# Will this change to a Trainium2 kernel pass its check?

The kernel runs 3 model parts in a row (t5enc, olmod, granited) on the 8 cores of one Trainium2 chip. It is written with Tile and Bass and kept as a source tree under src/, which a build step joins into one file. The check builds it, runs it in the instruction-level simulator with the race detector on, and compares the outputs with a reference. The source before the change passes.

## The change

~~~diff
--- a/src/olmod/config.py
+++ b/src/olmod/config.py
@@ -19,8 +19,8 @@
 NT = 4
 NR = NG // NT
 NEG = -(2.0**100)
-AHEAD = 2
-WARM_B, WARM_D = 12, 5
+AHEAD = 1
+WARM_D = 5
 def input_shard_spec():
     cols, own, cache = (None, EVERY), (EVERY,), (None, EVERY, None, None)
     return {
--- a/src/olmod/inputs.py
+++ b/src/olmod/inputs.py
@@ -9,8 +9,8 @@
     weights = [("w", lambda name=name: _projection(k, name)) for name in ("w_q", "w_k", "w_v")]
     keys, values = ([(which, lambda which=which, g=g: _cache(k, which, g)) for g in range(NG)] for which in "kv")
     mlp = [("mlp", lambda n=n: _mlp(k, n)) for n in range(4)]
-    units = [*weights, *keys[:-2], *values[:AHEAD], *keys[-2:], *values[AHEAD:], ("out", lambda: _out(k)), *mlp]
-    units += [("down", lambda: _down(k)), ("down", lambda: _last_down(k))]
+    units = [*weights, *keys[:-2], *values[:AHEAD], *keys[-2:], *values[AHEAD:], ("out", lambda: _out(k)), *mlp[:3]]
+    units += [("down", lambda: _down(k)), mlp[3], ("down", lambda: _last_down(k))]
     return LoadList(k.stream, k.name, units, PIECE)
 def _projection(k, name):
     k.wqkv.append(k.sb("wqkv", [P, DC, NL], BF16))
--- a/src/olmod/plan.py
+++ b/src/olmod/plan.py
@@ -5,23 +5,23 @@
 def _pages(span):
     return [span.at + PAGE * g for g in range(span.size // PAGE)]
 _KEYS = _pages(L) + _pages(K) + _pages(D)
-_VALUES = [G.at, M.at + 8192] + _KEYS[:-AHEAD]
+_VALUES = [M.at + 8192] + _KEYS[:-AHEAD]
 assert len(_KEYS) == len(_VALUES) == NG
 PLACES = {
     "wqkv": places(8192, I.at, N.at, M.at),
     "k": places(PAGE, *_KEYS),
     "v": places(PAGE, *_VALUES),
-    "kt": place(F.at, PAGE, 6),
+    "kt": places(PAGE, *_pages(I), *_pages(N), M.at, M.at + PAGE),
     "wo": place(I.at, 8192),
     "z_mine": place(I.at + PAGE, PAGE),
-    "gate": places(8192, F.at, F.at + 16384, L.at, K.at),
-    "up": places(8192, F.at + 8192, M.at, L.at + 8192, K.at + 8192),
-    "down": place(A.at, 8192, 3),
-    "down_f": place(B.at, PAGE, 2),
-    "x1n": place(B.at + 2 * PAGE, PAGE),
-    "res": place(B.at + 3 * PAGE, 2048),
-    "y_rows": place(B.at + 3 * PAGE + 2048, 2048),
-    "sg": place(B.at + 4 * PAGE, PAGE),
+    "gate": places(8192, L.at, K.at, K.at + 16384, M.at),
+    "up": places(8192, L.at + 8192, K.at + 8192, D.at, F.at),
+    "down": place(A.at + 20480, 8192, 3),
+    "down_f": place(A.at, PAGE, 2),
+    "x1n": place(A.at + 2 * PAGE, PAGE),
+    "res": place(A.at + 3 * PAGE, 2048),
+    "y_rows": place(A.at + 3 * PAGE + 2048, 2048),
+    "sg": place(A.at + 4 * PAGE, PAGE),
     "xn": place(J.at, PAGE),
     "gains": place(S.end - 1024, 1024),
     "d_mine": place(E.at + 3072, 544),
--- a/src/olmod/stages.py
+++ b/src/olmod/stages.py
@@ -4,7 +4,7 @@
 from src.olmod.attention import (
     denominators, keys_transpose, mix_to_rows, open_scores, scores, softmax, transpose_weights, weighted_values,
 )
-from src.olmod.config import AHEAD, B, DC, FH, HC, NG, NL, NR, NT, WARM_B, WARM_D
+from src.olmod.config import AHEAD, B, DC, FH, HC, NG, NL, NR, NT, WARM_D
 from src.olmod.consts import build_gains, build_rotation
 from src.olmod.mlp import down, finish_down, gate_up, silu_product, sum_partials, transpose_hidden
 from src.olmod.oproj import first_residual, first_residual_rows, output_projection, residual_on_pe
@@ -50,7 +50,6 @@
             scores(k, g // NT - 1, kt)
     row_scales(k)
     scores(k, NR - 1, kt)
-    k.loads.take(2)
     softmax(k)
     idle("part 3")
     transpose_weights(k)
@@ -58,7 +57,7 @@
         weighted_values(k, g)
         if g == 3:
             denominators(k)
-        if g - AHEAD in (NT - 1, 2 * NT - 1):
+        if g - AHEAD in (NT - 1, 2 * NT - 1, NG - AHEAD - 1):
             k.loads.take()
     mix_to_rows(k)
     k.exchange.gather_rows(k.a_all, k.a_mine, B)
@@ -66,12 +65,12 @@
     ex = k.exchange
     build_gains(k)
     idle("small loads", "part 4", "part 5")
-    k.loads.take(2)
-    idle("first loads")
+    k.loads.take()
     output_projection(k)
     ex.gather_rows(k.b_all, k.b_mine, B)
     residual_on_pe(k)
-    warm_pe(k, WARM_B, k.zeros, ring="tp")
+    idle("part 1", "part 2")
+    k.loads.take(2)
     first_residual(k)
     idle("constants")
     k.nc.scalar.preload_act_table_set("silu_and_others")
@@ -81,6 +80,7 @@
     gate_up(k, 1, range(DC // 2))
     transpose_hidden(k, 0)
     gate_up(k, 1, range(DC // 2, DC))
+    idle("first loads")
     silu_product(k, 1)
     k.nc.scalar.preload_act_table_set("natural_log_exp_and_others")
     down(k, range(3))
--- a/src/schedule.py
+++ b/src/schedule.py
@@ -17,7 +17,7 @@
 from src.t5enc import output as t5enc_output
 from src.t5enc import plan as t5enc_plan
 from src.t5enc import stages as t5enc
-from src.t5enc.config import DOWN_PARTS, TH, TT
+from src.t5enc.config import TT
 def run(tc, stack, ins, outs):
     program = Program(tc, stack)
     enc = Layer(program, "t5enc", t5enc_plan.PLACES, t5enc_plan.BANKS, ins, outs[0])
@@ -29,13 +29,13 @@
     t5enc.start(enc)
     t5enc.open_attention(enc)
     t5enc.attend(enc)
-    part = encoder_parts(enc)
+    t5enc_output.alloc_outputs(enc)
     first_loads = lambda: olmo.loads.until("k", behind=enc.last_mm)
     olmod.alloc_x(olmo)
-    t5enc.feed_forward(enc, [olmo.xn, olmo.ss_all], first_loads, lambda: first_rows(enc, olmo, part))
-    late = idle_work(enc, olmo, gran, part)
+    t5enc.feed_forward(enc, [olmo.xn, olmo.ss_all], first_loads, lambda: first_rows(enc, olmo))
+    late = idle_work(enc, olmo, gran)
     idle = lambda *names: [late.pop(name)() for name in names]
-    encoder_to_olmo(enc, olmo, part)
+    encoder_to_olmo(enc, olmo)
     olmod.attend(olmo, idle)
     olmod.feed_forward(olmo, idle)
     xt = olmo_to_granite(olmo, gran, idle)
@@ -44,8 +44,11 @@
     assert not late, list(late)
     for layer in (enc, olmo, gran):
         layer.loads.close()
-def idle_work(enc, olmo, gran, part):
-    return {f"part {n}": part for n in range(TH, TT)} | {
+def idle_work(enc, olmo, gran):
+    def part(n):
+        t5enc_output.down_part(enc, n)
+        t5enc_output.send_output(enc, n)
+    return {f"part {n}": lambda n=n: part(n) for n in range(1, TT)} | {
         "small loads": lambda: granited_inputs.load_small(gran),
         "first loads": lambda: gran.loads.take(START),
         "constants": lambda: granited.prepare(gran),
@@ -55,25 +58,14 @@
         "first keys": lambda: granited.while_scattered(gran),
         "more keys": lambda: granited.while_gathered(gran),
     }
-def encoder_parts(enc):
-    t5enc_output.alloc_outputs(enc)
-    parts = iter(range(len(DOWN_PARTS)))
-    def part(send=True):
-        n = next(parts)
-        t5enc_output.down_part(enc, n)
-        if send:
-            t5enc_output.send_output(enc, n)
-        return enc.yown[n]
-    return part
-def first_rows(enc, olmo, part):
-    columns_to_rows(enc.exchange, olmo.xn, part(send=False))
+def first_rows(enc, olmo):
+    t5enc_output.down_part(enc, 0)
+    columns_to_rows(enc.exchange, olmo.xn, enc.yown[0])
     olmod_inputs.load_rows(olmo)
     olmod_consts.build_constants(olmo)
     olmod_consts.build_attention_constants(olmo)
-def encoder_to_olmo(enc, olmo, part):
+def encoder_to_olmo(enc, olmo):
     olmo.loads.until("v")
-    for _ in range(1, TH):
-        part(send=False)
     olmo.loads.take(AHEAD + 2)
     olmod_consts.build_late_constants(olmo)
     enc.nc.scalar.preload_act_table_set("natural_log_exp_and_others")
@@ -81,8 +73,7 @@
     enc.exchange.close()
     olmod.alloc_landing(olmo)
     t5enc_output.open_outputs(enc, olmo.landing)
-    for n in range(TH):
-        t5enc_output.send_output(enc, n)
+    t5enc_output.send_output(enc, 0)
     olmod.alloc_sends(olmo)
 def olmo_to_granite(olmo, gran, idle):
     xt, packed = olmod.finish(olmo, idle, lambda: granited.input_tile(gran))
--- a/src/t5enc/output.py
+++ b/src/t5enc/output.py
@@ -4,7 +4,7 @@
 from src.t5enc.config import DC, DOWN_PARTS, FT, OUTPUT_PIECES, T, TH
 def alloc_outputs(k):
     k.yall = k.nc.dram_tensor("t5enc_rows", [T, CORES - 1, DC], BF16)
-    k.yown, k.down_done = [], []
+    k.yown = {}
 def open_outputs(k, landing):
     k.exchange.open([k.yall, *landing], sends=2 + len(landing), stream="out")
     k.exchange.ready(landing)
@@ -28,8 +28,7 @@
         pipe.signal(last, "pe")
         pipe.wait(nc.vector, "pe")
         pipe.signal(nc.vector.tensor_copy(own[:].rearrange("t (q m) -> t m q", m=2), acc[:]), "dve")
-    k.yown.append(own)
-    k.down_done.append(pipe.section)
+    k.yown[n] = own
 def send_output(k, n):
     tt, q0, q1 = DOWN_PARTS[n]
     rows, cols = slice(tt * P, (tt + 1) * P), slice(2 * q0, 2 * q1)
~~~

## Review

The diff drops k.down_done and turns k.yown from a list into a dictionary in src/t5enc/output.py, and it removes WARM_B from the config. This grep over src asks which lines still read down_done, yown, WARM_B, DOWN_PARTS, TH or down_part, and so which readers the change may leave behind.

~~~text
$ grep -rnE 'down_done|yown|WARM_B|DOWN_PARTS|\bTH\b|down_part|last_mm' src
src/olmod/stages.py:7:from src.olmod.config import AHEAD, B, DC, FH, HC, NG, NL, NR, NT, WARM_B, WARM_D
src/olmod/stages.py:74:    warm_pe(k, WARM_B, k.zeros, ring="tp")
src/olmod/config.py:23:WARM_B, WARM_D = 12, 5
src/schedule.py:20:from src.t5enc.config import DOWN_PARTS, TH, TT
src/schedule.py:33:    first_loads = lambda: olmo.loads.until("k", behind=enc.last_mm)
src/schedule.py:48:    return {f"part {n}": part for n in range(TH, TT)} | {
src/schedule.py:60:    parts = iter(range(len(DOWN_PARTS)))
src/schedule.py:63:        t5enc_output.down_part(enc, n)
src/schedule.py:66:        return enc.yown[n]
src/schedule.py:75:    for _ in range(1, TH):
src/schedule.py:84:    for n in range(TH):
src/t5enc/stages.py:4:from src.t5enc.config import FT, HALF, PAIRS, T, TH, TT
src/t5enc/stages.py:46:    order = [(half, pair, col) for half in range(2) for pair in range(PAIRS) for col in range(TH)]
src/t5enc/stages.py:122:    k.loads.take(behind=k.last_mm)
src/t5enc/norm.py:6:from src.t5enc.config import EPS, HALF, KT, SQUARE_GROUPS, T, TH, TT, XC
src/t5enc/norm.py:33:    rp = k.ps("R", [P, TH, P], F32, slot=bank)
src/t5enc/norm.py:46:        cols = slice(h * TH, (h + 1) * TH)
src/t5enc/norm.py:47:        rsqrt_pow(k, k.rstd[:, cols], ms[:, cols], k.mhalf[:, 0:TH])
src/t5enc/norm.py:48:        k.rstd_pairs.append(split_rstd(k, k.rstd[:, cols], TH, slot=h))
src/t5enc/norm.py:59:    tp = k.ps("tot", [P, TH], F32)
src/t5enc/norm.py:60:    for i in range(TH):
src/t5enc/norm.py:63:    ms = k.sb("ms", [P, TH], F32)
src/t5enc/norm.py:65:    rstd = k.sb("rstdh", [P, TH], F32)
src/t5enc/norm.py:66:    rsqrt_newton(k, rstd, ms[:], *(k.sb("newton", [P, TH], dtype, slot=i) for i, dtype in enumerate((I32, F32, F32))))
src/t5enc/norm.py:67:    k.rstdh_pair = split_rstd(k, rstd[:], TH)
src/t5enc/config.py:6:TH = HALF // P
src/t5enc/config.py:19:DOWN_PARTS = tuple((tt, 0, P) for tt in range(TT))
src/t5enc/output.py:4:from src.t5enc.config import DC, DOWN_PARTS, FT, OUTPUT_PIECES, T, TH
src/t5enc/output.py:7:    k.yown, k.down_done = [], []
src/t5enc/output.py:11:def down_part(k, n):
src/t5enc/output.py:13:    tt, q0, q1 = DOWN_PARTS[n]
src/t5enc/output.py:14:    half, i = divmod(tt, TH)
src/t5enc/output.py:17:    own = k.sb("yown", [P, 2 * (q1 - q0)], BF16, slot=n)
src/t5enc/output.py:31:    k.yown.append(own)
src/t5enc/output.py:32:    k.down_done.append(pipe.section)
src/t5enc/output.py:34:    tt, q0, q1 = DOWN_PARTS[n]
src/t5enc/output.py:36:    k.exchange.to_rank0(lambda rank: k.yall[rows, rank - 1, cols], k.yown[n][:])
src/t5enc/output.py:37:    k.nc.gpsimd.dma_start(out=k.out[rows, cols], in_=k.yown[n][:])
src/t5enc/project.py:4:from src.t5enc.config import DC, E, HALF, KT, PAIRS, T, TH, TT, XC
src/t5enc/project.py:59:        out=k.qT[:, pair, h * TH : (h + 1) * TH, ::-1],
(49 lines in all)
~~~

The grep showed down_done read nowhere outside src/t5enc/output.py in its printed lines, 40 of 49, and down_part defined at line 11 of that file. From that line this read asks which tiles, banks and weights down_part reads, because the change delays part 1 until after the OLMo output projection.

~~~text
$ cat -n src/t5enc/output.py | sed -n '1,60p'
1	from src.common.matmul import accumulate
2	from src.common.pipeline import Pipeline
3	from src.common.types import BF16, CORES, F32, P
4	from src.t5enc.config import DC, DOWN_PARTS, FT, OUTPUT_PIECES, T, TH
5	def alloc_outputs(k):
6	    k.yall = k.nc.dram_tensor("t5enc_rows", [T, CORES - 1, DC], BF16)
7	    k.yown, k.down_done = [], []
8	def open_outputs(k, landing):
9	    k.exchange.open([k.yall, *landing], sends=2 + len(landing), stream="out")
10	    k.exchange.ready(landing)
11	def down_part(k, n):
12	    nc = k.nc
13	    tt, q0, q1 = DOWN_PARTS[n]
14	    half, i = divmod(tt, TH)
15	    wd = k.wd[:].rearrange("p i (q m) -> p i m q", m=2)
16	    acc = k.ps("down", [P, 2, q1 - q0], F32, slot=n)
17	    own = k.sb("yown", [P, 2 * (q1 - q0)], BF16, slot=n)
18	    with Pipeline(k, f"down_{n}") as pipe:
19	        pipe.done("pe", *k.hidall[half], k.wd, k.x1res, k.const["ident"])
20	        pipe.done("dve", acc, own)
21	        hidden = [
22	            (k.hidall[half][j][:, r, i * P : (i + 1) * P], wd[:, r * FT + j, :, q0:q1]) for j in range(FT) for r in range(CORES)
23	        ]
24	        accumulate(nc, acc[:], hidden, stop=False)
25	        for m in range(2):
26	            residual = (k.x1res[:, m, tt * P : (tt + 1) * P], k.const["ident"][:, q0:q1])
27	            last = accumulate(nc, acc[:, m, :], [residual], start=False, stop=m == 1)
28	        pipe.signal(last, "pe")
29	        pipe.wait(nc.vector, "pe")
30	        pipe.signal(nc.vector.tensor_copy(own[:].rearrange("t (q m) -> t m q", m=2), acc[:]), "dve")
31	    k.yown.append(own)
32	    k.down_done.append(pipe.section)
33	def send_output(k, n):
34	    tt, q0, q1 = DOWN_PARTS[n]
35	    rows, cols = slice(tt * P, (tt + 1) * P), slice(2 * q0, 2 * q1)
36	    k.exchange.to_rank0(lambda rank: k.yall[rows, rank - 1, cols], k.yown[n][:])
37	    k.nc.gpsimd.dma_start(out=k.out[rows, cols], in_=k.yown[n][:])
38	def settle_outputs(k):
39	    k.exchange.settle_rank0(k.yall[:])
40	def store_outputs(k, queue):
41	    flat = k.yall[:].rearrange("t r d -> t (r d)")
42	    def piece(rows):
43	        kw = dict(cond=k.at_rank0, bounds_check="skip_entire_dma")
44	        return lambda: queue.dma_start(out=k.out[rows, DC:], in_=flat[rows], **kw)
45	    n = T // OUTPUT_PIECES
46	    return [piece(slice(n * i, n * (i + 1))) for i in range(OUTPUT_PIECES)]
~~~

Lines 15 to 30 show that down_part reads k.hidall[half], k.wd, k.x1res and k.const["ident"], and fills the PSUM tile down and the SBUF tile yown. The schedule hunk names src/t5enc/plan.py as PLACES and BANKS. Where do these tiles and banks lie there?

~~~text
$ cat -n src/t5enc/plan.py | sed -n '1,75p'
1	from src.common.arena import pack, place, places
2	from src.common.spans import A, B, C, D, E, F, G, H, I, J, K, M, N, O, Q, S
3	from src.t5enc.config import FT, HALF, T, TT, ZW
4	_QKV = C.at + 4096
5	_MIX = F.at
6	_HID1 = A.at + 20480
7	assert _HID1 + 6144 * (FT - 1) == B.end
8	assert J.end == K.at == _MIX + 54272
9	PLACES = {
10	    "xraw": place(A.at, 24576),
11	    "mixall": places(12288, A.at + 12288, A.at),
12	    "xgT": place(B.at, 24576),
13	    "wd": place(A.at, 20480),
14	    "wk": place(_QKV, 8192),
15	    "wq": place(_QKV + 8192, 8192),
16	    "wv": place(_QKV + 16384, 8192),
17	    "x1all": places(12288, M.at, C.at),
18	    "gs": place(_QKV + 8192, 4 * HALF, 2),
19	    "us": place(_QKV + 11264, 4 * HALF, 2),
20	    "ge": place(_QKV + 14336, 4 * HALF, 2),
21	    "hid": place(_QKV + 17408, 2 * HALF, 4),
22	    "yown": place(E.at, 512, 8),
23	    "kT": place(_MIX, 3072),
24	    "qT": place(_MIX + 3072, 3072),
25	    "v": place(_MIX + 6144, 3072),
26	    "Z": place(_MIX + 9216, 2 * ZW, 4),
27	    "SB": place(_MIX + 20480, 4 * T, 3),
28	    "P": place(_MIX + 29696, 2 * T, 4),
29	    "PT": place(_MIX + 35840, 4 * TT * HALF, 2),
30	    "warm": place(_MIX + 20480, 1024),
31	    "junk": place(_MIX + 23552, 2048),
32	    "junk2": place(_MIX + 35840, 2048),
33	    "hidall": places(6144, *(F.at + 6144 * j for j in range(FT)), *(_HID1 + 6144 * j for j in range(FT - 1)), F.at + 6144 * FT),
34	    "Rh": place(H.at, 3072),
35	    "wg": place(K.at, 20480),
36	    "wu": place(K.at + 20480, 15360),
37	    "wu_late": place(K.at + 35840, 5120),
38	    "wo": place(N.at, 8192),
39	}
40	PLACES |= pack(
41	    [(O.at, S.end)],
42	    {
43	        "xsl": 3072, "x1res": 3072, "mix": 3072, "x1g": 3072, "R": 3072, "sq": (768, 2), "flip": 256, "gT": 64, "gT2": 32,
44	        "gv": 256, "gv2": 512, "ss": 96, "ms": 32, "rstd": 32, "rstdh": 32, "hi": (32, 2), "lo": (32, 2), "mhalf": 32,
45	        "total": 32, "ssown": 1536, "ssall0": 1536, "nmax": (32, 4), "rsum": (32, 4), "probe": 32, "newton": (32, 3),
46	    },
47	)
48	assert PLACES["sq"].slots[-1] + 768 == Q.end and D.end == E.at and G.end == H.at
49	PLACES["ssall"] = places(1536, *PLACES.pop("ssall0").slots, *PLACES["R"].slots)
50	BANKS = {
51	    "warm": (2,),
52	    "gains": (3, 4),
53	    "R": (4, 5),
54	    "k": (0, 1, 2, 3),
55	    "xT": (4, 5, 6, 7),
56	    "acc": (7, 6),
57	    "S": (0, 2),
58	    "PT": (4, 5),
59	    "ss": (6, 4),
60	    "tot": (7,),
61	    "ffn": (0, 1, 2, 3),
62	    "down": (4, 5, 6, 5, 3, 2),
63	}
~~~

Still from the diff: src/olmod/plan.py writes offsets as letters L, K, D, G, M, I, N, F, A, B, J, S and E. This grep over src asks where these spans get their bytes and which plans import them.

~~~text
$ grep -rnE '^[A-Z](, [A-Z])* = |^from src.*(span|layout|memory|regions|place)|Span\(|_Span|def places?\(|def span' src
src/olmod/config.py:2:B = 48
src/olmod/config.py:6:S = 256
src/olmod/plan.py:1:from src.common.arena import pack, place, places
src/olmod/plan.py:2:from src.common.spans import A, B, C, D, E, F, G, H, I, J, K, L, M, N, O, Q, S
src/common/spans.py:16:    return Span(at, size)
src/common/spans.py:17:A = _span(24576)
src/common/spans.py:18:B = _span(20480)
src/common/spans.py:19:C = _span(16384)
src/common/spans.py:20:D = _span(8192)
src/common/spans.py:21:E = _span(4096)
src/common/spans.py:22:F = _span(24576)
src/common/spans.py:23:G = _span(12288)
src/common/spans.py:24:H = _span(3072)
src/common/spans.py:25:I = _span(8192)
src/common/spans.py:26:J = _span(6144)
src/common/spans.py:27:K = _span(24576)
src/common/spans.py:28:L = _span(16384)
src/common/spans.py:29:M = _span(12288)
src/common/spans.py:30:N = _span(8192)
src/common/spans.py:31:O = _span(6144)
src/common/spans.py:32:Q = _span(10752)
src/common/spans.py:33:S = _span(5984)
src/common/arena.py:4:from src.common.spans import SHARED
src/common/arena.py:12:def place(at, size, slots=1):
src/common/arena.py:14:def places(size, *at):
src/common/consts.py:1:from src.common.spans import SHARED
src/common/types.py:9:P = 128
src/common/types.py:11:D = 2048
src/build.py:181:    def place(name):
src/granited/config.py:6:E = 64
src/granited/plan.py:1:from src.common.arena import pack, place, places
src/granited/plan.py:2:from src.common.spans import A, B, C, D, E, F, G, H, I, J, K, L, M, N, O, Q, S
src/t5enc/config.py:2:T = 768
src/t5enc/config.py:7:E = 64
src/t5enc/plan.py:1:from src.common.arena import pack, place, places
src/t5enc/plan.py:2:from src.common.spans import A, B, C, D, E, F, G, H, I, J, K, M, N, O, Q, S
~~~

The spans put F at 73728, G at 98304, A at 0 and B at 24576 by their sizes, and hidall half 0 lies from F on while part banks are 4, 5, 6, 5, 3, 2. From the diff hunk in src/olmod/plan.py, which OLMo tiles and banks lie on A, B, F, G, O to S and banks 5 and 6?

~~~text
$ cat -n src/olmod/plan.py | sed -n '1,80p'
1	from src.common.arena import pack, place, places
2	from src.common.spans import A, B, C, D, E, F, G, H, I, J, K, L, M, N, O, Q, S
3	from src.olmod.config import AHEAD, NG
4	PAGE = 4096
5	def _pages(span):
6	    return [span.at + PAGE * g for g in range(span.size // PAGE)]
7	_KEYS = _pages(L) + _pages(K) + _pages(D)
8	_VALUES = [G.at, M.at + 8192] + _KEYS[:-AHEAD]
9	assert len(_KEYS) == len(_VALUES) == NG
10	PLACES = {
11	    "wqkv": places(8192, I.at, N.at, M.at),
12	    "k": places(PAGE, *_KEYS),
13	    "v": places(PAGE, *_VALUES),
14	    "kt": place(F.at, PAGE, 6),
15	    "wo": place(I.at, 8192),
16	    "z_mine": place(I.at + PAGE, PAGE),
17	    "gate": places(8192, F.at, F.at + 16384, L.at, K.at),
18	    "up": places(8192, F.at + 8192, M.at, L.at + 8192, K.at + 8192),
19	    "down": place(A.at, 8192, 3),
20	    "down_f": place(B.at, PAGE, 2),
21	    "x1n": place(B.at + 2 * PAGE, PAGE),
22	    "res": place(B.at + 3 * PAGE, 2048),
23	    "y_rows": place(B.at + 3 * PAGE + 2048, 2048),
24	    "sg": place(B.at + 4 * PAGE, PAGE),
25	    "xn": place(J.at, PAGE),
26	    "gains": place(S.end - 1024, 1024),
27	    "d_mine": place(E.at + 3072, 544),
28	    "ss_all": place(E.at + 3072, 384),
29	    "e": place(N.at, 4352),
30	    "et": place(N.at + 4352, 3264),
31	    "x1t": place(N.at, 1536),
32	    "mt_all": place(N.at + 1536, 1536),
33	    "junk": place(N.at + 3072, 256, 2),
34	    "hidt": place(N.at + 3584, 384, 2),
35	}
36	PLACES |= pack(
37	    [C.whole], {"a_all": 4096, "b_all": 4160, "z_all": 4096, "d_all": 2080, "a_mine": 512, "b_mine": 544, "ss_m": 32}
38	)
39	PLACES |= pack(
40	    [(J.at + PAGE, J.end), Q.whole, H.whole],
41	    {
42	        "zeros": 1024, "ident_f": 512, "ones_f": 512, "row_b": 1536, "row_g": 1024, "kt_new": 3072, "v_new": 3072,
43	        "mask_b": 1280, "qm": 768, "rot": 512, "perm": 192, "cols": 32,
44	    },
45	)
46	PLACES |= pack([(E.at + 3072 + 544, E.end)], {"perm_f": 384, "mask_a": 64, "eps": 32})
47	PLACES |= pack(
48	    [(O.at, O.at + 3072), (S.at, S.end - 1024)],
49	    {
50	        "xt": 1536, "sq": 384, "ss_mine": 384, "qkg": 768, "vn": 512, "ss_row": 32, "ss_junk": 384, "scales": 32, "mx": 32, "m": 32,
51	        "nb": 32, "sums": 32, "den": 32, "diag_den": 384, "rden": 384, "mixt": 192, "ss_a": 32, "r_a": 32, "diag": 96, "y_moves": 64,
52	        "ss_parts": 32, "hid": (1024, 2),
53	    },
54	)
55	BANKS = {
56	    "tp": (7, 5, 6),
57	    "b": (0, 1, 2, 3, 4),
58	    "sum": (2, 3),
59	    "x2": (0, 1),
60	}
~~~

The span list shows the byte map; the stages hunk moves parts 1 and 2 behind residual_on_pe and delays the first Granite loads. What does the order of OLMo stages in lines 1 to 80 of src/olmod/stages.py look like, with the idle and k.loads calls around it?

~~~text
$ cat -n src/olmod/stages.py | sed -n '1,80p'
1	from src.common.exchange import halves
2	from src.common.matmul import warm_pe
3	from src.common.types import BF16, CORES, F32, P
4	from src.olmod.attention import (
5	    denominators, keys_transpose, mix_to_rows, open_scores, scores, softmax, transpose_weights, weighted_values,
6	)
7	from src.olmod.config import AHEAD, B, DC, FH, HC, NG, NL, NR, NT, WARM_B, WARM_D
8	from src.olmod.consts import build_gains, build_rotation
9	from src.olmod.mlp import down, finish_down, gate_up, silu_product, sum_partials, transpose_hidden
10	from src.olmod.oproj import first_residual, first_residual_rows, output_projection, residual_on_pe
11	from src.olmod.output import open_residual, second_residual
12	from src.olmod.qkv import project_qk, project_v, rotate_qk, row_scales, transpose_x
13	from src.olmod.rows import ROW, ROWS2
14	def alloc_x(k):
15	    k.xn = k.sb("xn", [B, CORES, NL], BF16)
16	    k.x = k.xn[:].rearrange("b r n -> b (r n)")
17	    k.ss_all = k.sb("ss_all", [CORES, 2 * B], F32)
18	    k.v_dram = k.nc.dram_tensor("v_new_rows", [B, NL], BF16)
19	def alloc_landing(k):
20	    k.a_all = k.sb("a_all", [B, CORES, NL], BF16)
21	    k.b_all = k.sb("b_all", [B, CORES, ROW], F32)
22	    k.z_all = k.sb("z_all", [B, CORES, NL], BF16)
23	    k.d_all = k.sb("d_all", [ROWS2, 4, ROW], F32)
24	    k.nc.gpsimd.memset(k.d_all[:], 0.0)
25	    k.ss_m = k.sb("ss_m", [ROWS2, 1], F32)
26	    k.nc.gpsimd.memset(k.ss_m[:], 1.0)
27	    k.landing = [k.a_all, k.b_all, k.z_all, k.d_all]
28	def alloc_sends(k):
29	    k.a_mine, k.b_mine = k.sb("a_mine", [B, NL], BF16), k.sb("b_mine", [B, ROW], F32)
30	    k.hid = [k.sb("hid", [B, HC], BF16) for _ in range(2)]
31	    k.hidt = [k.sb("hidt", [P, FH, B], BF16) for _ in range(2)]
32	    k.junk = [k.sb("junk", [B, P], BF16) for _ in range(2)]
33	def project(k):
34	    transpose_x(k)
35	    project_qk(k)
36	    k.exchange.stack_row(k.ss_all, k.ss_mine)
37	    project_v(k)
38	def attend(k, idle):
39	    build_rotation(k)
40	    kt = {0: keys_transpose(k, 0)}
41	    rotate_qk(k)
42	    for g in range(NG):
43	        if g:
44	            kt[g] = keys_transpose(k, g)
45	        if g + AHEAD < NG:
46	            k.loads.take(1 if g + AHEAD < NG - 1 else 2)
47	        if g == 2:
48	            open_scores(k)
49	        if g % NT == 0 and g:
50	            scores(k, g // NT - 1, kt)
51	    row_scales(k)
52	    scores(k, NR - 1, kt)
53	    k.loads.take(2)
54	    softmax(k)
55	    idle("part 3")
56	    transpose_weights(k)
57	    for g in range(NG):
58	        weighted_values(k, g)
59	        if g == 3:
60	            denominators(k)
61	        if g - AHEAD in (NT - 1, 2 * NT - 1):
62	            k.loads.take()
63	    mix_to_rows(k)
64	    k.exchange.gather_rows(k.a_all, k.a_mine, B)
65	def feed_forward(k, idle):
66	    ex = k.exchange
67	    build_gains(k)
68	    idle("small loads", "part 4", "part 5")
69	    k.loads.take(2)
70	    idle("first loads")
71	    output_projection(k)
72	    ex.gather_rows(k.b_all, k.b_mine, B)
73	    residual_on_pe(k)
74	    warm_pe(k, WARM_B, k.zeros, ring="tp")
75	    first_residual(k)
76	    idle("constants")
77	    k.nc.scalar.preload_act_table_set("silu_and_others")
78	    gate_up(k, 0, range(DC))
79	    silu_product(k, 0)
80	    idle("rotations")
~~~

The plan lines and the diff show x1n, res, y_rows and sg moving from B onto A, where wd lies until part 2, and OLMo ring tp using banks 7, 5, 6 while parts 1 and 2 use 5 and 6. Which tiles and banks does src/olmod/oproj.py, imported by stages line 10, allocate before and after the moved parts?

~~~text
$ cat -n src/olmod/oproj.py | sed -n '1,80p'
1	from src.common.matmul import accumulate, side_by_side
2	from src.common.transpose import columns, copier, transposes
3	from src.common.types import ALU, BF16, D, F32, P
4	from src.olmod.config import B, DC
5	from src.olmod.rows import column_halves, inverse_rms, pack_half, sum_squares, values
6	def output_projection(k):
7	    mt = k.sb("mt_all", [P, DC, B], BF16)
8	    rows = k.a_all[:].rearrange("b r n -> b (r n)")
9	    for half in range(2):
10	        part = range(DC // 2 * half, DC // 2 * (half + 1))
11	        ps = k.ps("tp", [P, DC // 2, B], BF16)
12	        transposes(k.nc, ps, columns(rows, DC, part), k.const["ident"])
13	        copier(k.nc, half)[1](mt[:, part.start : part.stop, :], ps[:])
14	    _, ps = column_halves(k)
15	    side_by_side(k.nc, ps, [[(mt[:, c, :], k.wo[:, c, P * n : P * (n + 1)]) for n in range(2)] for c in range(DC)])
16	    for n in range(2):
17	        pack_half(k, n, ps, k.gains[:, 0, :], k.b_mine)
18	def residual_on_pe(k):
19	    k.ps_x1 = [k.ps("b", [P, DC // 2, B], F32) for _ in range(2)]
20	    for c, cols in enumerate(columns(k.x, DC)):
21	        part = [(cols, k.const["ident"][:B, :B])]
22	        accumulate(k.nc, k.ps_x1[c // 8][:, c % 8, :], part, start=c % 8 == 0, stop=False, skip_group_check=True)
23	def first_residual(k):
24	    nc = k.nc
25	    rows = k.a_all[:].rearrange("b r n -> b (r n)")
26	    ss = k.sb("ss_a", [B, 1], F32)
27	    sum_squares(k, ss[:], k.b_all)
28	    k.r_a = k.sb("r_a", [B, 1], F32)
29	    inverse_rms(k, k.r_a[:], ss[:])
30	    nc.vector.tensor_copy(k.a_all[:], values(k.b_all))
31	    diag = k.sb("diag", [B, B], BF16)
32	    nc.vector.tensor_scalar(diag[:], k.ident_f[:B, :B], k.r_a[:], None, ALU.mult)
33	    k.x1t = k.sb("x1t", [P, DC, B], BF16)
34	    for half in range(2):
35	        part = range(DC // 2 * half, DC // 2 * (half + 1))
36	        for i, cols in enumerate(columns(rows, DC, part)):
37	            accumulate(nc, k.ps_x1[half][:, i, :], [(cols, diag[:])], start=False, skip_group_check=True)
38	        copier(nc, half)[1](k.x1t[:, part.start : part.stop, :], k.ps_x1[half][:])
39	def first_residual_rows(k):
40	    k.nc.gpsimd.memset(k.x1n[32:64], 0.0)
41	    for n in range(2):
42	        x = k.x[:, D // 2 * n : D // 2 * (n + 1)].rearrange("b (r n) -> b r n", r=4)
43	        y = values(k.b_all)[:, 4 * n : 4 * n + 4, :]
44	        k.nc.vector.scalar_tensor_tensor(k.x1n[64 * n : 64 * n + B], y, k.r_a[:], x, ALU.mult, ALU.add)
~~~

The oproj lines show that residual_on_pe opens two tiles of ring b, banks 0 to 4, and that output_projection takes two tp tiles; x1n is written in first_residual_rows. This grep asks where x1n, res, y_rows, sg, down and down_f are allocated, and where sb, ps, to_rank0 and take are defined.

~~~text
$ grep -rnE 'sb\("(x1n|res|y_rows|sg|down|down_f|gate|up|kt)"|ps\("(tp|down)"|rank0\(|def (sb|ps|take|until|done|first_loads|load_small|_mlp|_down|_last_down|prepare)\b|START|\.(store_outputs|settle_outputs)|alloc_x1n' src
src/olmod/output.py:16:    rows = k.sb("y_rows", [64 + n, 4, NL], BF16)
src/olmod/inputs.py:36:def _mlp(k, n):
src/olmod/inputs.py:52:def _down(k):
src/olmod/inputs.py:54:def _last_down(k):
src/olmod/inputs.py:55:    k.x1n = k.sb("x1n", [P, 4, NL], F32)
src/olmod/inputs.py:56:    k.res = k.sb("res", [P, 4, NL], BF16)
src/olmod/inputs.py:57:    k.sg = k.sb("sg", [B, 2, FL // 2], F32)
src/olmod/mlp.py:19:    tp = k.ps("tp", [P, FH, B], BF16)
src/olmod/attention.py:8:    kt = k.sb("kt", [P, NJ, P], BF16)
src/olmod/attention.py:11:        ps = k.ps("tp", [P, n, P], BF16)
src/olmod/attention.py:49:        ps = k.ps("tp", [P, j1 - j0, PAIRS], BF16)
src/olmod/attention.py:74:    ps = k.ps("tp", [B, HL, HD], BF16)
src/olmod/qkv.py:9:    ps = k.ps("tp", [P, DC, B], BF16)
src/olmod/qkv.py:41:    ps_v = k.ps("tp", [B, NL], F32)
src/olmod/qkv.py:50:    ps_t = k.ps("tp", [P, 2, B], F32)
src/olmod/oproj.py:11:        ps = k.ps("tp", [P, DC // 2, B], BF16)
src/schedule.py:9:from src.granited.config import GATHERED, SCATTERED, START
src/schedule.py:42:    gran.loads.beside = t5enc_output.store_outputs(enc, enc.nc.sync)
src/schedule.py:50:        "first loads": lambda: gran.loads.take(START),
src/schedule.py:54:        "settle": lambda: t5enc_output.settle_outputs(enc),
src/common/arena.py:45:    def take(self, kind, name, slot, n):
src/common/arena.py:49:    def sb(self, arena, name, shape, dtype, slot=None, skip=0):
src/common/arena.py:55:    def ps(self, arena, name, shape, dtype, slot=None):
src/common/stream.py:61:    def take(self, n=1, behind=None):
src/common/stream.py:70:    def until(self, name, behind=None):
src/common/exchange.py:60:    def to_rank0(self, target, mine):
src/common/exchange.py:71:    def settle_rank0(self, every):
src/common/program.py:30:    def sb(self, name, shape, dtype, slot=None, skip=0):
src/common/program.py:32:    def ps(self, name, shape, dtype, slot=None):
src/common/pipeline.py:23:    def done(self, what, *tiles):
src/granited/stages.py:11:def prepare(k):
src/granited/config.py:10:START, SCATTERED, GATHERED = 4, 1, 4
src/granited/inputs.py:38:def load_small(k):
src/granited/consts.py:16:    k.kt = k.sb("kt", [P, BATCH, KT_PITCH], BF16)
src/t5enc/output.py:16:    acc = k.ps("down", [P, 2, q1 - q0], F32, slot=n)
src/t5enc/output.py:36:    k.exchange.to_rank0(lambda rank: k.yall[rows, rank - 1, cols], k.yown[n][:])
src/t5enc/output.py:39:    k.exchange.settle_rank0(k.yall[:])
src/t5enc/inputs.py:58:def _down(k):
~~~

The grep places x1n, res and sg in src/olmod/inputs.py lines 55 to 57, inside _last_down; y_rows comes in src/olmod/output.py line 16. The inputs hunk reorders mlp[3] behind _down. What do _mlp, _down and _last_down allocate and load, and in what order?

~~~text
$ cat -n src/olmod/inputs.py | sed -n '1,72p'
1	from src.common.stream import KIB, Load, LoadList, by_partition, row
2	from src.common.types import BF16, D, F32, P
3	from src.olmod.config import AHEAD, B, DC, FL, HD, HL, NG, NJ, NL
4	PIECE = 8 * KIB
5	def load_list(k):
6	    k.kc, k.vc, k.wg, k.wu = [], [], [None] * DC, [None] * DC
7	    k.wd, k.wd_tiles = [[None] * 4 for _ in range(2)], [[], []]
8	    k.wqkv = []
9	    weights = [("w", lambda name=name: _projection(k, name)) for name in ("w_q", "w_k", "w_v")]
10	    keys, values = ([(which, lambda which=which, g=g: _cache(k, which, g)) for g in range(NG)] for which in "kv")
11	    mlp = [("mlp", lambda n=n: _mlp(k, n)) for n in range(4)]
12	    units = [*weights, *keys[:-2], *values[:AHEAD], *keys[-2:], *values[AHEAD:], ("out", lambda: _out(k)), *mlp]
13	    units += [("down", lambda: _down(k)), ("down", lambda: _last_down(k))]
14	    return LoadList(k.stream, k.name, units, PIECE)
15	def _projection(k, name):
16	    k.wqkv.append(k.sb("wqkv", [P, DC, NL], BF16))
17	    return [Load(k.wqkv[-1], by_partition(k.ins[name], DC), piece=2 * KIB)]
18	def _cache(k, which, g):
19	    flat = k.ins[f"{which}_past"].rearrange("b h s e -> (b h s e)").rearrange("(g p f) -> p g f", g=NG, p=P)
20	    t = k.sb(which, [P, NJ * HD], BF16, slot=g)
21	    (k.kc if which == "k" else k.vc).append(t)
22	    return [Load(t, flat[:, g, :])]
23	def load_rows(k):
24	    k.row_b = k.sb("row_b", [1, 6, P], BF16)
25	    k.row_g = k.sb("row_g", [1, 2, NL], BF16)
26	    moves = []
27	    for i, name in enumerate(("cos", "sin")):
28	        moves += [Load(k.row_b, k.ins[name][:, :], part=k.row_b[:, i, 64 * h : 64 * h + 64]) for h in range(2)]
29	    for i, name in ((2, "g_qn"), (4, "g_kn")):
30	        moves.append(Load(k.row_b, k.ins[name][:].rearrange("(o h e) -> o h e", o=1, h=HL), part=k.row_b[:, i : i + 2, :]))
31	    moves += [Load(k.row_g, row(k.ins[name]), part=k.row_g[:, i, :]) for i, name in enumerate(("g_a2", "g_m2"))]
32	    k.stream.small("olmod_rows", moves, k.nc.scalar)
33	def _out(k):
34	    k.wo = k.sb("wo", [P, DC, NL], BF16)
35	    return [Load(k.wo, by_partition(k.ins["w_o"], DC))]
36	def _mlp(k, n):
37	    loads = []
38	    for place, chunks in (("gate", k.wg), ("up", k.wu)):
39	        t = k.sb(place, [P, 4, FL], BF16, slot=n)
40	        chunks[4 * n : 4 * n + 4] = [t[:, c, :] for c in range(4)]
41	        loads.append(Load(t, by_partition(k.ins[f"w_{place}"], DC)[:, 4 * n : 4 * n + 4, :]))
42	    return loads
43	def _down_rows(k):
44	    return k.ins["w_down"].rearrange("(h p f) n -> h p f n", h=2, f=4)
45	def _down_blocks(k, place, half, f0, n):
46	    t = k.sb(place, [P, n, D], BF16)
47	    k.wd_tiles[half].append(t)
48	    for f in range(n):
49	        cols = t[:, f, :].rearrange("p (n q k) -> p n q k", n=2, q=2)
50	        k.wd[half][f0 + f] = [[cols[:, n, q, :] for q in range(2)] for n in range(2)]
51	    return Load(t, _down_rows(k)[half][:, f0 : f0 + n, :])
52	def _down(k):
53	    return [_down_blocks(k, "down", half, f0, 2) for half, f0 in ((0, 0), (0, 2), (1, 0))]
54	def _last_down(k):
55	    k.x1n = k.sb("x1n", [P, 4, NL], F32)
56	    k.res = k.sb("res", [P, 4, NL], BF16)
57	    k.sg = k.sb("sg", [B, 2, FL // 2], F32)
58	    return [_down_blocks(k, "down_f", 1, f, 1) for f in (2, 3)]
~~~

The inputs lines show down_f, x1n, res and sg allocated together in _last_down, which the changed take(2) reaches behind parts 1 and 2, and mlp units of four chunks each. The part itself runs inside a Pipeline from src/common/pipeline.py. How do done, wait and signal there order the part against other users of its bytes?

~~~text
$ cat -n src/common/pipeline.py | sed -n '1,75p'
1	from contextlib import ExitStack
2	class Pipeline:
3	    def __init__(self, k, name):
4	        self.k, self.name = k, name
5	        self.counts, self.tiles, self.table = {}, {}, {}
6	        self.section = None
7	    def __enter__(self):
8	        self.stack = ExitStack()
9	        guard = self.k.tc.tile_critical(name=f"{self.k.name}_{self.name}", done=self.table)
10	        self.section = self.stack.enter_context(guard)
11	        return self
12	    def __exit__(self, kind, value, trace):
13	        if kind is None:
14	            for what, count in self.counts.items():
15	                self.table[(self.k.sem(what), count)] = self.tiles.get(what, [])
16	        return self.stack.__exit__(kind, value, trace)
17	    def signal(self, instruction, what):
18	        instruction.then_inc(self.k.sem(what), 1)
19	        self.counts[what] = self.counts.get(what, 0) + 1
20	        return self.counts[what]
21	    def wait(self, engine, what, count=None):
22	        engine.wait_ge(self.k.sem(what), self.counts[what] if count is None else count)
23	    def done(self, what, *tiles):
24	        self.tiles.setdefault(what, []).extend(tiles)
~~~

Pipeline hands tile_critical a table of semaphore counts with tiles, so hidall half 0, wd and x1res are released by part 2's pe count. Granite's small loads from the idle hunk now run while hidall half 0, F to G+6144, and wd still live. Where does src/granited/plan.py, shown in the span grep, lay its tiles?

~~~text
$ cat -n src/granited/plan.py | sed -n '1,75p'
1	from src.common.arena import pack, place, places
2	from src.common.spans import A, B, C, D, E, F, G, H, I, J, K, L, M, N, O, Q, S
3	from src.granited.config import BATCH, KT_PITCH
4	PLACES = {
5	    "kc": places(8192, D.at, I.at),
6	    "wq": places(8192, K.at + 16384, K.at),
7	    "wo": places(8192, K.at + 8192, B.at + 8192),
8	    "wk": place(G.at, 2048),
9	    "wv": place(G.at + 2048, 2048),
10	    "vc": place(G.at + 4096, 8192),
11	    "wkv": place(M.at + 8192, 4096),
12	    "gains": place(H.end - 192, 192),
13	    "gain_g_a": place(H.end - 1216, 1024),
14	    "own_half": place(H.end - 1280, 64),
15	    "angles_wide": place(H.end - 1792, 512),
16	    "angles": place(H.end - 1920, 128),
17	    "wgu": places(16384, L.at, F.at, A.at, A.at + 16384),
18	    "wd": places(8192, F.at + 16384, M.at, C.at, C.at + 8192),
19	}
20	assert A.end == B.at
21	PLACES |= pack([(N.at, O.end)], {"mg": (1024, 2), "xm": (1024, 2), "hg": (2048, 2), "xa": (1024, 2), "out": 4096})
22	PLACES |= pack(
23	    [Q.whole, (B.at + 16384, B.end)],
24	    {
25	        "kt": 2 * BATCH * KT_PITCH, "rot_q0": 256, "rot_q1": 256, "rot_k": 256, "mask": 64, "ones_d": 256, "eps": 32,
26	        "keep": 256, "swap": 256, "cos_sin": 32, "rot_full": 256, "rep_m": 256, "xt_in": 1024, "x_own": 512,
27	    },
28	)
29	PLACES |= pack(
30	    [J.whole, S.whole, E.whole, (H.at, H.end - 1280)],
31	    {
32	        "ptx": 4352, "gain_g_m": 1024, "xr": (256, 2), "qx": 2112, "xg": 1024, "qkv": 192, "vrep": 256, "p": 512, "vxp": 256,
33	        "mixn": 128, "hz": 512, "th": 512, "zu": 512, "hid": 256, "last": 128, "mix_send": (256, 2), "x_send": (128, 2),
34	        "h_send": (256, 2), "fin": 512, "diag": (128, 2), "dsum": (32, 2), "hi": (64, 2), "lo": (64, 2), "root": (128, 2),
35	        "rstd": (128, 2), "bias": (32, 2), "sums": (32, 2), "pn": (32, 2), "tot": (32, 2), "rinv": (32, 2), "pr": (32, 2), "hr": (32, 2),
36	    },
37	)
38	BANKS = {
39	    "s": (0,),
40	    "kt": (2, 3),
41	    "first": (5, 6),
42	    "mm": (4, 5, 6),
43	    "small": (7,),
44	}
~~~

The plan puts wk and wv on G to G+4096, inside hidall half 0, and wgu slots 2 and 3 on A, where x1n, res, y_rows and sg now lie. From the earlier grep, load_small is at src/granited/inputs.py line 38. Which tiles do the small loads fill, and which units are the first four, the next one and the next four?

~~~text
$ cat -n src/granited/inputs.py | sed -n '1,70p'
1	from src.common.stream import Load, LoadList, by_chunk, by_partition
2	from src.common.types import BF16, OWN, P
3	from src.granited.config import BATCHES, E, HID, KCH, LAYERS
4	def load_list(k):
5	    k.w, units = {}, []
6	    for l in range(LAYERS):
7	        names = [(_wq, l), (_wkv, l), (_vc, l)] if l else [(_kc, 0), (_wkv, 0), (_wq, 0), (_vc, 0)]
8	        gate_up = [(_wgu, l, half, which) for half in range(2) for which in range(2)]
9	        keys = [(_kc, l + 1)] if l + 1 < LAYERS else []
10	        names += [(_wo, l), *(keys + gate_up if l else gate_up + keys)]
11	        units += names + [(_wd, l, a) for a in range(2)]
12	    units = [(f"layer {args[0]}", lambda unit=unit, args=args: unit(k, *args)) for unit, *args in units]
13	    return LoadList(k.stream, k.name, units, batches=BATCHES)
14	def _tile(k, key, place, shape, slot=0):
15	    if key not in k.w:
16	        k.w[key] = k.sb(place, [P, *shape], BF16, slot=slot)
17	    return k.w[key]
18	def _rows(k, name, l):
19	    return by_partition(k.ins[name][l], KCH)
20	def _wq(k, l):
21	    return [Load(_tile(k, ("wq", l), "wq", [KCH, 256], l), _rows(k, "w_q", l))]
22	def _wkv(k, l):
23	    return [Load(_tile(k, (name, l), name, [KCH, E]), _rows(k, "w_" + name[1], l)) for name in ("wk", "wv")]
24	def _kc(k, l):
25	    return [Load(_tile(k, ("kc", l), "kc", [64 * E], l), k.ins["k_past"][l].rearrange("b o (q s) e -> (b o q) (s e)", q=4))]
26	def _vc(k, l):
27	    src = k.ins["v_past"][l].rearrange("(b1 b2) o (p c) e -> (b2 o p) b1 (c e)", b2=2, c=4)
28	    return [Load(_tile(k, ("vc", l), "vc", [16, 4 * E]), src)]
29	def _wo(k, l):
30	    return [Load(_tile(k, ("wo", l), "wo", [KCH, OWN], l), by_chunk(k.ins["w_o"][l]))]
31	def _wgu(k, l, half, which):
32	    t = _tile(k, ("wgu", l, half), "wgu", [2, KCH // 2, HID], 2 * (l % 2) + half)
33	    rows = slice(half * KCH // 2, (half + 1) * KCH // 2)
34	    return [Load(t, _rows(k, ("w_gate", "w_up")[which], l)[:, rows, :], part=t[:, which])]
35	def _wd(k, l, a):
36	    t = _tile(k, ("wd", l, a), "wd", [KCH, OWN], 2 * (l % 2) + a)
37	    return [Load(t, k.ins["w_down"][l].rearrange("(a p c) n -> a p c n", a=2, c=KCH)[a])]
38	def load_small(k):
39	    k.gains = k.sb("gains", [P, 2 * LAYERS, KCH], BF16)
40	    k.angles = k.sb("angles", [1, 2, 32], BF16)
41	    loads = [Load(k.angles, k.ins[name][:, :], part=k.angles[:, i, :]) for i, name in enumerate(("cos", "sin"))]
42	    for i, name in enumerate(("g_a", "g_m")):
43	        src = k.ins[name].rearrange("l (p c) -> p l c", c=KCH)
44	        loads.append(Load(k.gains, src, part=k.gains[:, LAYERS * i : LAYERS * (i + 1), :]))
45	    k.stream.small("granited_rows", loads, k.nc.scalar)
~~~

Granite's units run kc, wkv, wq, vc for the first four, then wo, then wgu on L and F; small loads fill gains and angles on H. So neither small loads nor the first nine units touch A, and G is filled behind part 2. Open, since src/common/exchange.py, src/common/arena.py and the later part of src/olmod/stages.py were not read: does the check bear out a pass?

## Verdict

1. Parts 1 and 2 move behind residual_on_pe. They read hidall half 0 (F to G+6144), wd (A, 20480 bytes) and x1res (t5enc/output.py 19-26). Before, they ran ahead of OLMo's attention.
2. OLMo memory: the new plan moves kt to I, N and M and drops G from the values. down starts at A+20480, where wd ends, and 3*8192 ends it at B.end; hidall half 1 there is read by parts 3 to 5, before take(). down_f, x1n, res and sg on A, and up slot 3 on F, come with take(2) behind part 2. Closed by program order; Pipeline hands tile_critical the release counts.
3. mlp units 0 to 2 follow weighted_values 4, 8 and 11; with AHEAD 1 the values on L, on the first four pages of K, and on the rest of K and D are read by then. Takes add up to the list; closed.
4. Granite: small loads lie on H (granited/inputs.py 38-45). First loads use D, G and K+16384, now behind gate_up(1), the last reader of mlp2; closed. wgu on A comes in layer 1, likely after x1n's last read.
5. Banks 5 and 6: output_projection's tp tiles are copied before part 1; residual_on_pe takes two tiles of ring b, whose banks are 0 to 4. Closed in order.
6. Open: counts of to_rank0 with the new send order in exchange.py, unread. Six sends remain, so likely harmless; this weighs most. Likely passes.

Forecast: passes.

## The check

~~~text
tile_stack_t5enc_olmod_granited.py: 49 modules, 2341 lines
Relative error of output 0 in the simulator: 3.907e-03
Relative error of output 1 in the simulator: 6.218e-03
Relative error of output 2 in the simulator: 7.130e-03
1 passed
~~~

## What the pass rests on

The check passed, all three relative errors below 1e-2, so the open count in to_rank0 did no harm; the cause is not shown by that. The safety likely rests on parts 1 and 2 standing before take(2). How does src/common/arena.py, found by the earlier grep, treat a tile whose bytes a later allocation takes over?

~~~text
$ cat -n src/common/arena.py | sed -n '1,75p'
1	import math
2	from dataclasses import dataclass
3	import concourse.bass as bass
4	from src.common.spans import SHARED
5	from src.common.types import P, size_of
6	BANK_BYTES = 2048
7	BANKS = 8
8	@dataclass(frozen=True)
9	class Place:
10	    slots: tuple
11	    size: int
12	def place(at, size, slots=1):
13	    return Place(tuple(at + i * size for i in range(slots)), size)
14	def places(size, *at):
15	    return Place(at, size)
16	def pack(spans, sizes):
17	    spans, out = [list(s) for s in spans], {}
18	    for name, size in sizes.items():
19	        size, slots = size if isinstance(size, tuple) else (size, 1)
20	        size = -(-size // 32) * 32
21	        span = next((s for s in spans if s[1] - s[0] >= size * slots), None)
22	        assert span, f"no room for {name} ({size} x {slots}): {spans}"
23	        out[name] = place(span[0], size, slots)
24	        span[0] += size * slots
25	    return out
26	class Arena:
27	    def __init__(self, tc, stack):
28	        self.sbuf = stack.enter_context(tc.tile_pool(name="arena", bufs=1))
29	        self.psum = stack.enter_context(tc.tile_pool(name="banks", bufs=1, space=bass.MemoryType.PSUM))
30	        self.made = 0
31	    def _label(self, name):
32	        self.made += 1
33	        return f"{name}_{self.made}"
34	    def sbuf_tile(self, name, shape, dtype, at):
35	        label = self._label(name)
36	        return self.sbuf.tile(shape, dtype, name=label, tag=label, offset=at)
37	    def psum_tile(self, name, shape, dtype, bank):
38	        label = self._label(name)
39	        return self.psum.tile(shape, dtype, name=label, tag=label, offset=bank * BANK_BYTES)
40	class Plan:
41	    def __init__(self, prefix, places, banks):
42	        self.prefix, self.places, self.banks, self.turn = prefix, places, banks, {}
43	        for name, p in places.items():
44	            assert all(at % 32 == 0 and 0 <= at and at + p.size <= SHARED.at for at in p.slots), (prefix, name, p)
45	    def take(self, kind, name, slot, n):
46	        if slot is None:
47	            slot = self.turn[kind, name] = (self.turn.get((kind, name), -1) + 1) % n
48	        return slot % n
49	    def sb(self, arena, name, shape, dtype, slot=None, skip=0):
50	        where = self.places[name]
51	        size = math.prod(shape[1:]) * size_of(dtype)
52	        assert shape[0] <= P and skip + size <= where.size, f"{self.prefix}.{name}: {skip} + {size} bytes in {where}"
53	        at = where.slots[self.take("sb", name, slot, len(where.slots))] + skip
54	        return arena.sbuf_tile(f"{self.prefix}_{name}", shape, dtype, at)
55	    def ps(self, arena, name, shape, dtype, slot=None):
56	        ring = self.banks[name]
57	        size = math.prod(shape[1:]) * size_of(dtype)
58	        bank = ring[self.take("ps", name, slot, len(ring))]
59	        assert bank * BANK_BYTES + size <= BANKS * BANK_BYTES, f"{self.prefix}.{name}: bank {bank} + {size} bytes"
60	        return arena.psum_tile(f"{self.prefix}_ps_{name}", shape, dtype, bank)
~~~

The arena lines place each tile by byte offset, with a fresh tag, in one of two tile pools (SBUF or PSUM), and free nothing by themselves. What do the library's Python files say of pool tiles at a given offset and of their overlap with older tiles?

~~~text
$ grep -rnE 'offset: |overlap|potentially conflicting|after (it is|being) released|released' lib/concourse
(library or docs, not printed)
~~~

The grep pointed to lib/concourse/tile_rust.pyi line 128, a pool tile's offset argument, and did not show how overlap is treated. Which lines of docs tell what a fixed-offset tile does to an older tile on the same bytes?

~~~text
$ grep -rnE 'offset=|fixed offset|tile slot|same bytes|released|implicit release|still (in use|live)' docs
(library or docs, not printed)
~~~

The grep pointed to docs/trainium-docs/programming-models/02-tile.md lines 48 to 65: tiles with offsets may overlap, and Tile makes a tile's first write wait for the last use of the tiles that were written before it on the same bytes. What do these lines say of the older tile when a newer one is written on its bytes?

~~~text
$ cat -n docs/trainium-docs/programming-models/02-tile.md | sed -n '46,67p'
(library or docs, not printed)
~~~

By that page the first write of a tile waits for the last use of the tiles that were written before it on the same bytes, so a late part would likely hold up loads. Does src set the scheduler's order or priority by name?

~~~text
$ grep -rnE 'manual_schedule|high_priority|TileContext|tile_context|priority|schedule\(|reuse_waits|nc\.sync|queue=|queues' src
src/schedule.py:27:    stack.enter_context(tc.manual_schedule())
src/schedule.py:42:    gran.loads.beside = t5enc_output.store_outputs(enc, enc.nc.sync)
src/schedule.py:83:    olmod_output.store(olmo, olmo.nc.sync)
src/common/stream.py:29:            run, dma = [], self._start(load, self.nc.sync)
src/common/stream.py:43:                    self.nc.sync.wait_ge(sem, seen[lane])
src/common/stream.py:45:                self._start(load, self.nc.sync).then_inc(sem, 16)
src/granited/residual.py:40:    nc.sync.dma_start(out=k.out[:, :], in_=every[:])
src/t5enc/stages.py:43:    k.at_rank0 = k.nc.sync.partition_id() == 0
~~~

The grep showed tc.manual_schedule at src/schedule.py line 27 and the load starts on nc.sync in src/common/stream.py, so inside that region, opened without engines=, each engine keeps the emission order. The order picked is parts 1 and 2 ahead of gate_up(k, 0, range(DC)). Does the kernel still build once they stand right behind it?

up slot 3 now lies on F.at and down_f on A.at, the bytes of hidall half 0 and of wd, which parts 1 and 2 still read on PE. The loads' first writes wait for those last reads. The order of the idle call ahead of gate_up(k, 0) keeps this free of a cycle. With the parts behind gate_up(k, 0), which needs all sixteen chunks and so up slot 3, PE should wait for a load that waits for a later PE read: a deadlock, likely found at the build.

~~~diff
--- a/src/olmod/stages.py
+++ b/src/olmod/stages.py
@@ -69,12 +69,12 @@
     output_projection(k)
     ex.gather_rows(k.b_all, k.b_mine, B)
     residual_on_pe(k)
-    idle("part 1", "part 2")
     k.loads.take(2)
     first_residual(k)
     idle("constants")
     k.nc.scalar.preload_act_table_set("silu_and_others")
     gate_up(k, 0, range(DC))
+    idle("part 1", "part 2")
     silu_product(k, 0)
     idle("rotations")
     gate_up(k, 1, range(DC // 2))
~~~

Likely a deadlock, reported by Tile's scheduler at the build before the cores run: gate_up on PE should wait for the load into up slot 3, whose write waits for part 1 or part 2, which stand behind gate_up on PE.

~~~text
tile_stack_t5enc_olmod_granited.py: 49 modules, 2341 lines
E   concourse.bass_interp.DeadlockException: Deadlock detected!
E   Tile olmod_up_522_4240 (needed by I-8883, InstRemoteWaitInc from src/common/stream.py:37) is waiting for a slot of tag 'olmod_up_522' (without tag= or offset=, a tile's tag is its name) of pool 'arena' (bufs=1); live tiles on the bytes of that tag's free slots: t5enc_hidall_280_1613, t5enc_hidall_281_1614.
E   If tiles on the same bytes must be live at the same time, give one of them other bytes, for example with offset= or a larger ring window.
Core 0 deadlocked waiting for tile slot olmod_up_522_4240 (space=SB, bytes=1048576, tag=Some("olmod_up_522_arena_95")) in I-8883
(cores stuck: [0]; every core's waits and its program are in check.log)
1 failed
~~~

## Why

In the changed kernel, parts 1 and 2 (down_part in src/t5enc/output.py) read hidall half 0 from F on. They stand ahead of take(2), which loads up slot 3 onto F.at, and of gate_up(k, 0, range(DC)), which needs it; this version passed. Moved right behind that gate_up, they likely closed a cycle: gate_up needs the load, and the load waits for their later reads on PE. The build's deadlock fits: olmod_up_522 waits for a slot while two t5enc_hidall tiles are live on its bytes. The messages name neither gate_up nor wd, and the try crossed take(2) too, so neither order is isolated. Both passing versions emitted parts 1 and 2 before OLMo work using new tiles on hidall half 0's bytes in F; the failing one, after a gate_up needing such a tile.

Read before the verdict: src/t5enc/output.py:1-60, src/t5enc/plan.py:1-75, src/olmod/plan.py:1-80, src/olmod/stages.py:1-80, src/olmod/oproj.py:1-80, src/olmod/inputs.py:1-72, src/common/pipeline.py:1-75, src/granited/plan.py:1-75, src/granited/inputs.py:1-70.
